# Will this change to a Trainium2 kernel pass its check?

The kernel runs 3 model parts in a row (starcoder3, gmlpb, pe) on the 8 cores of one Trainium2 chip. It is written with Tile and Bass and kept as a source tree under src/, which a build step joins into one file. The check builds it, runs it in the instruction-level simulator with the race detector on, and compares the outputs with a reference. The source before the change passes.

## The change

~~~diff
--- a/src/common/collect.py
+++ b/src/common/collect.py
@@ -2,8 +2,6 @@
     return k.mem["pick"][:, 128 - 16 * t : 128 - 16 * t + rows]
 def shifted(k, count, shift, rows):
     return k.mem["wide"][0:count, 128 - shift : 128 - shift + rows]
-def row_pick(k, row, rows):
-    return k.mem["ident"][:, row : row + 1].to_broadcast([128, rows])
 def add_parts(k, bank, received, rows, extra):
     psum = k.bank(bank)[0:rows, :]
     pairs = [(picker(k, t, rows), part) for t, part in enumerate(received)] + extra
--- a/src/common/setup.py
+++ b/src/common/setup.py
@@ -21,8 +21,6 @@
     with section(k, "matrices"):
         k.pool.memset(m["ones"][:], 1.0)
         k.pool.memset(m["vec_rows1"][:], 0.0)
-        for which in range(2):
-            k.pool.memset(m[f"sc_bias{which}"][:], 0.0)
         consts.half_turn(k, m["half_turn"][:])
         consts.causal_mask(k, m["causal"][:])
         consts.window_mask(k, m["window"][:])
--- a/src/gmlpb/layer.py
+++ b/src/gmlpb/layer.py
@@ -4,6 +4,7 @@
 from src.common.setup import turn_vectors
 from src.gmlpb import features, loads, positions, rows
 from src.gmlpb.config import ROWS, TILES
+from src.pe import layer as pe_layer
 from src.pe.config import SCALE
 def vectors(k):
     with section(k, "gm_vectors"):
@@ -41,6 +42,8 @@
         k.rest.send(meet, others)
         for one in outputs:
             one.send(meet)
+    if b:
+        pe_layer.loads_all(k)
     rows.collect(k, b, x, out)
 def run(k):
     m = k.mem
--- a/src/pe/layer.py
+++ b/src/pe/layer.py
@@ -19,7 +19,6 @@
         meet.gather_turned(m["pe_h"][:], m["pe_h_own"])
         k.rest.send(meet, range(4, 5))
         y1.send(meet)
-    loads_all(k)
     enter.tables(k)
     for one in (*before, y1):
         one.write()
--- a/src/starcoder3/down.py
+++ b/src/starcoder3/down.py
@@ -1,6 +1,5 @@
 from src.common.collect import add_parts, shifted
 from src.starcoder3.config import A, B, CHUNKS, COLS, P, ROWS, UP_BLOCKS
-from src.starcoder3.residual import bias
 def group(k, parts, t, j, ready=None):
     m, chunk = k.mem, A if t < B.first else B
     hid, at = m[f"sc_hid{chunk.name}"], P * (t - chunk.first)
@@ -17,7 +16,7 @@
     m, cols = k.mem, slice(0, 512)
     received = [m[f"sc_low_recv{t}"][:] for t in range(5)]
     residual = [(shifted(k, c.rows, 16 * c.first, ROWS), m[f"sc_x1{c.name}"][:, cols]) for c in CHUNKS]
-    psum, summed = add_parts(k, bank, received, ROWS, [bias(k, 1, 0, ROWS)] + residual)
+    psum, summed = add_parts(k, bank, received, ROWS, residual)
     k.DVE.wait(summed)
     return k.DVE.mark(k.dve.tensor_copy(m["sc_y0"][:], psum))
 def high_rows(k, chunk, j, banks, on_act):
@@ -25,7 +24,7 @@
     x1 = m[f"sc_x1{chunk.name}"]
     received = [m[f"sc_high_recv{t}"][:, 512 * (j - 1) : 512 * j] for t in chunk.tiles]
     residual = m["ident"][0:rows, 0:rows], x1[:, cols]
-    psum, summed = add_parts(k, bank, received, rows, [bias(k, 1, j, rows), residual])
+    psum, summed = add_parts(k, bank, received, rows, [residual])
     line, copy = (k.ACT, k.act.copy) if on_act else (k.DVE, k.dve.tensor_copy)
     line.wait(summed)
     point = line.mark(copy(x1[:, cols], psum))
--- a/src/starcoder3/kv.py
+++ b/src/starcoder3/kv.py
@@ -6,7 +6,7 @@
     m = k.mem
     with section(k, "sc_kv"):
         psum = k.bank(PSUM)[0:ROWS, :]
-        k.pe.matmul(psum, m["ones"][96:97, 0:ROWS], m["sc_bias0"][96:97, 0:512], start=True, stop=False)
+        k.pe.matmul(psum, m["ones"][0:1, 0:ROWS], m["sc_bias_kv"][:], start=True, stop=False)
         for kt, (g, i) in enumerate(group_of(GROUPS)):
             for which, name in enumerate("kv"):
                 w, out = m[f"sc_w{name}{kt // 6}"][:, kt % 6, :], psum[:, 256 * which : 256 * which + 256]
--- a/src/starcoder3/layer.py
+++ b/src/starcoder3/layer.py
@@ -10,9 +10,8 @@
 from src.starcoder3.config import A, B, COLS, TILES, UP_BLOCKS
 def first_loads(k):
     k.stream.send([loads.rows(k)])
-    k.side_stream.send([loads.affine(k), loads.vectors(k), loads.rotation(k), *loads.bias_rows(k)])
-    k.stream.send([load for g in range(4) for load in loads.w_kv(k, g)])
-    k.stream.send([loads.w_q(k, g) for g in range(4)] + loads.residual(k))
+    k.side_stream.send([loads.affine(k), loads.vectors(k), loads.rotation(k), loads.bias_kv(k)])
+    k.stream.send([load for g in range(4) for load in loads.w_kv(k, g)] + [loads.w_q(k, 0)])
 def other_vectors(k):
     name, dmas = k.vec.loads(1, gm_loads.vectors(k) + pe_loads.vectors(k))
     dmas += k.vec.own_loads(1, gm_loads.own_vectors(k), GM_BLOCKS, GM_OWN)
@@ -23,6 +22,8 @@
         ln1.affine(k)
         ln1.run(k)
         ln1.send(k, meet)
+        k.stream.hold(["sc_h0"])
+        k.stream.send([loads.w_q(k, g) for g in range(1, 4)] + loads.residual(k))
         ln1.vectors(k)
         ln1.tables(k)
         kv.run(k)
@@ -30,6 +31,8 @@
     k.stream.hold(["sc_h3"])
     k.stream.send([loads.w_o(k, h) for h in range(3)] + [loads.w_up(k, g) for g in range(4)])
     other_vectors(k)
+    for c in (A, B):
+        residual.add_bias(k, c, "b_o")
     q.run(k)
     k.stream.send([loads.w_down(k, b) for b in range(3)])
 def attention(k):
@@ -38,41 +41,44 @@
     with meeting(k, outs) as meet:
         woven.run("sc_att0", 10)
         attend.send(k, meet, [0, 1])
-        woven.run("sc_att1", 3)
-        attend.send(k, meet, [2])
+        woven.run("sc_att1", 2)
         def sum_piece(mixed, j):
             residual.piece_stats(k, A, j, residual.collect_piece(k, A, j, woven.banks))
         woven.extra = [lambda mixed, j=j: sum_piece(mixed, j) for j in range(COLS)]
         woven.run("sc_att2", 3)
+        residual.norm(k, A)
+        woven.run("sc_att3", 1)
         with section(k, "sc_turnA"):
-            n, scaled = residual.norm(k, A)
-            turns, parts = Ring([2, 3]), Parts(k, Ring([6, 7]), ("act",))
-            for j in range(COLS):
-                if j == 2:
-                    residual.turn(k, A, n, scaled, turns, (1,))
+            scaled = residual.scale(k, A)
+            turns, parts = Ring([1, 2, 3]), Parts(k, Ring([6, 7]), ("act",))
+            attend.project(k, parts, TILES - 1, 0)
+            residual.turn(k, A, scaled, turns)
+            for j in range(1, COLS):
                 attend.project(k, parts, TILES - 1, j)
             turns.over(k)
             parts.banks.over(k)
         meet.gather_turned(m["sc_h2A"][:], m["sc_h2A_own"])
-        attend.send(k, meet, [3, 4])
+        attend.send(k, meet, range(2, TILES))
+        residual.add_bias(k, A, "b_down")
         gm_layer.vectors(k)
         hidden_a(k)
         meet.gather_turned(m["sc_h2B"][:], m["sc_h2B_own"])
+        residual.add_bias(k, B, "b_down")
 def hidden_a(k):
     with section(k, "sc_upA0"):
         banks, sums = Ring([4, 5, 6, 7]), Ring([0, 1])
-        for b in range(2):
+        for b in range(3):
             up.block(k, A, b, banks)
         for j in range(COLS):
             residual.piece_stats(k, B, j, residual.collect_piece(k, B, j, sums))
-        for b in range(2, 4):
-            up.block(k, A, b, banks)
         banks.over(k)
         sums.over(k)
+    residual.norm(k, B)
     with section(k, "sc_upA1"):
-        turns, banks = Ring([2, 3]), Ring([4, 5, 6, 7])
-        n, scaled = residual.norm(k, B)
-        residual.turn(k, B, n, scaled, turns, (1,))
+        turns, banks = Ring([1, 2, 3]), Ring([4, 5, 6, 7])
+        scaled = residual.scale(k, B)
+        up.block(k, A, 3, banks)
+        residual.turn(k, B, scaled, turns)
         for b in range(4, UP_BLOCKS):
             up.block(k, A, b, banks)
         turns.over(k)
--- a/src/starcoder3/ln1.py
+++ b/src/starcoder3/ln1.py
@@ -5,16 +5,17 @@
 from src.starcoder3.config import GROUPS, KT, P, SCALE, TILES, TOKENS
 def run(k):
     m = k.mem
+    with section(k, "sc_stats"):
+        small = m["small"]
+        stats, mv = small[:, 0:36].rearrange("p (n s) -> p n s", s=6), small[:, 48:50]
+        row_stats(k, m["sc_x"][:], stats, mv)
     with section(k, "sc_ln1"):
-        x, n, small = m["sc_x"], m["sc_n"], m["small"]
-        mv = small[:, 48:50]
-        rstd = row_stats(k, x[:], small[:, 0:36].rearrange("p (n s) -> p n s", s=6), mv)
-        scaled = center_scale(k, n[:], x[:], mv, rstd, pieces=4)
-        banks, first = Ring(range(4)), 0
+        n, banks, first = m["sc_n"], Ring(range(4)), 0
+        scaled = center_scale(k, n[:], m["sc_x"][:], m["small"][:, 48:50], None, pieces=2)
         for g, blocks in enumerate(GROUPS):
             gain, bias = (lambda b: k.affine("g_a", b)), (lambda b: k.affine("b_a", b))
             own, view = m[f"sc_h_own{g}"], n[:].rearrange("r (p k) -> r k p", k=KT)
-            point = turn_rows(k, own, view, range(first, first + blocks), scaled, gain, bias, banks, on_act=g == 1)
+            point = turn_rows(k, own, view, range(first, first + blocks), scaled, gain, bias, banks, on_act=g in (1, 3))
             k.over(point, f"sc_h_own{g}")
             first += blocks
         banks.over(k)
--- a/src/starcoder3/loads.py
+++ b/src/starcoder3/loads.py
@@ -17,15 +17,9 @@
 def rotation(k):
     out = k.mem["sc_rot_raw"]
     return "sc_rot_raw", [(out[:, i], k.ins["starcoder3_" + n].rearrange("(p i) d -> p i d", p=P)) for i, n in enumerate(("cos", "sin"))]
-def bias_rows(k):
-    loads = []
-    for which, name in enumerate(("b_o", "b_down")):
-        out = k.mem[f"sc_bias{which}"]
-        loads.append((f"sc_bias{which}", [(out[0:96:32, :], k.ins["starcoder3_" + name].rearrange("(i f) -> i f", i=3))]))
-    for i, name in enumerate(("b_k", "b_v")):
-        row = k.ins["starcoder3_" + name][0:256].unsqueeze(0)
-        loads[0][1].append((k.mem["sc_bias0"][96:97, 256 * i : 256 * i + 256], row))
-    return loads
+def bias_kv(k):
+    out = k.mem["sc_bias_kv"]
+    return "sc_bias_kv", [(out[:, 256 * i : 256 * i + 256], k.ins["starcoder3_" + n][:].unsqueeze(0)) for i, n in enumerate(("b_k", "b_v"))]
 def w_kv(k, g):
     return [whole(k, f"sc_w{n}{g}", tiles(k.ins["starcoder3_w_" + n])[:, 6 * g : 6 * g + 6, :]) for n in "kv"]
 def w_q(k, g):
--- a/src/starcoder3/plan.py
+++ b/src/starcoder3/plan.py
@@ -9,8 +9,7 @@
     for i, c in enumerate(CHUNKS):
         at(f"sc_x1{c.name}", [c.rows, WIDTH], BF16, s + 6144 * i, ("start", "end"))
     s += 12288
-    at("sc_bias0", [128, 1024], BF16, s, ("start", "sc_collectA"))
-    at("sc_bias1", [128, 1024], BF16, s + 2048, ("start", "end"))
+    at("sc_bias_kv", [1, 512], BF16, s, ("start", "sc_kv"))
     places = {"bias0": s, "att": s + 4096, "mix": s + 16640, "h2own": s + 20480, "end": s + 24320}
     attention(at, places)
     at("sc_h2A_own", [128, KT, A.rows], BF16, places["h2own"], ("sc_collectA", "sc_upA"))
--- a/src/starcoder3/residual.py
+++ b/src/starcoder3/residual.py
@@ -1,15 +1,17 @@
-from src.common.collect import add_parts, row_pick
+from src.common.collect import add_parts
+from src.common.kern import OP
 from src.common.norm_rows import center_scale, inverse_root
+from src.common.order import section
 from src.common.spread import turn_rows
-from src.starcoder3.config import COLS, KT
-def bias(k, which, col, rows):
-    half = 512 * (col % 2)
-    return row_pick(k, 32 * (col // 2), rows), k.mem[f"sc_bias{which}"][:, half : half + 512]
+from src.starcoder3.config import KT, WIDTH
+def add_bias(k, chunk, name):
+    x1, row = k.mem[f"sc_x1{chunk.name}"], k.ins["starcoder3_" + name][:].unsqueeze(0)
+    k.pool.dma_start(out=x1[:], in_=row.to_broadcast([chunk.rows, WIDTH]), accum_op=OP.add, max_dma_last_dim=3072)
 def collect_piece(k, chunk, j, banks):
     m, rows, cols, bank = k.mem, chunk.rows, slice(512 * j, 512 * j + 512), banks.take(k.PE)
     x1 = m[f"sc_x1{chunk.name}"]
     received = [m[f"sc_recv{t}"][:, cols] for t in chunk.tiles]
-    psum, summed = add_parts(k, bank, received, rows, [bias(k, 0, j, rows), (m["ident"][0:rows, 0:rows], x1[:, cols])])
+    psum, summed = add_parts(k, bank, received, rows, [(m["ident"][0:rows, 0:rows], x1[:, cols])])
     k.ACT.wait(summed)
     point = k.ACT.mark(k.act.copy(x1[:, cols], psum))
     banks.free(point)
@@ -19,20 +21,20 @@
     k.DVE.wait(ready)
     return k.DVE.mark(k.dve.bn_stats(stats[0 : chunk.rows], x1[:, 512 * j : 512 * j + 512]))
 def norm(k, chunk):
-    m, small, rows = k.mem, k.mem["small"], chunk.rows
-    x1, n, mv = m[f"sc_x1{chunk.name}"], m[f"sc_n2{chunk.name}"], small[:, 50:52]
-    k.DVE.wait_own()
-    k.DVE.mark(k.dve.bn_aggr(mv[:rows, :], small[:rows, 0:36].rearrange("p (n s) -> p n s", s=6)))
-    k.DVE.wait_own()
-    rstd = inverse_root(k, mv[:rows, 1:2])
-    return n, center_scale(k, n[:], x1[:], mv, rstd, pieces=3)
-def turn(k, chunk, n, ready, banks, act_groups=()):
-    own, last = k.mem[f"sc_h2{chunk.name}_own"], {}
-    for g in range(3):
-        blocks = range(8 * g, 8 * g + 8)
-        gain, bias_ = (lambda b: k.affine("g_m", b)), (lambda b: k.affine("b_m", b))
-        piece = own[:, 8 * g : 8 * g + 8, :]
-        point = turn_rows(k, piece, n[:].rearrange("r (p k) -> r k p", k=KT), blocks, ready, gain, bias_, banks, g in act_groups)
+    rows, mv = chunk.rows, k.mem["small"][:, 50:52]
+    with section(k, f"sc_norm{chunk.name}"):
+        k.DVE.mark(k.dve.bn_aggr(mv[:rows, :], k.mem["small"][:rows, 0:36].rearrange("p (n s) -> p n s", s=6)))
+        k.DVE.wait_own()
+        inverse_root(k, mv[:rows, 1:2])
+def scale(k, chunk):
+    x1, n, mv = k.mem[f"sc_x1{chunk.name}"], k.mem[f"sc_n2{chunk.name}"], k.mem["small"][:, 50:52]
+    return center_scale(k, n[:], x1[:], mv, None, pieces=3)
+def turn(k, chunk, ready, banks):
+    own, n, last = k.mem[f"sc_h2{chunk.name}_own"], k.mem[f"sc_n2{chunk.name}"], {}
+    gain, bias = (lambda b: k.affine("g_m", b)), (lambda b: k.affine("b_m", b))
+    for g, (first, blocks) in enumerate(((0, 7), (7, 10), (17, 7))):
+        piece, view = own[:, first : first + blocks, :], n[:].rearrange("r (p k) -> r k p", k=KT)
+        point = turn_rows(k, piece, view, range(first, first + blocks), ready, gain, bias, banks, g == 1)
         last[point[0]] = point
     k.over(list(last.values()), f"sc_h2{chunk.name}_own")
 
~~~

## Review

The change moves the starcoder3 biases b_o and b_down from matmul terms to accumulating DMAs on k.pool (b_k and b_v stay a matmul term), moves weight loads and splits norm sections. This listing asks which files src/ holds.

~~~text
$ wc -l src/*
    1 src/NAME
  206 src/build.py
   27 src/common/arena.py
   54 src/common/attention.py
   12 src/common/collect.py
   28 src/common/consts.py
   40 src/common/exchange.py
   15 src/common/flip.py
   40 src/common/kern.py
   26 src/common/norm_rows.py
   47 src/common/order.py
   21 src/common/parts.py
   11 src/common/root.py
   25 src/common/rope.py
   12 src/common/rows.py
   41 src/common/setup.py
   11 src/common/softmax.py
   10 src/common/spread.py
   22 src/common/stream.py
   29 src/common/vectors.py
   33 src/common/weave.py
    6 src/gmlpb/config.py
   73 src/gmlpb/features.py
   50 src/gmlpb/layer.py
   35 src/gmlpb/loads.py
   39 src/gmlpb/plan.py
   39 src/gmlpb/positions.py
   25 src/gmlpb/rows.py
    7 src/main.py
   42 src/pe/attend.py
    8 src/pe/config.py
   32 src/pe/enter.py
   58 src/pe/layer.py
   21 src/pe/loads.py
   24 src/pe/mlp.py
   30 src/pe/owned.py
   39 src/pe/plan.py
   38 src/pe/qkv.py
   28 src/schedule.py
   19 src/shards.py
    3 src/stages.py
   49 src/starcoder3/attend.py
   21 src/starcoder3/config.py
   34 src/starcoder3/down.py
   32 src/starcoder3/kv.py
  103 src/starcoder3/layer.py
   41 src/starcoder3/ln1.py
   44 src/starcoder3/loads.py
   74 src/starcoder3/plan.py
   40 src/starcoder3/q.py
   37 src/starcoder3/residual.py
   48 src/starcoder3/rest.py
   14 src/starcoder3/up.py
 1864 total
~~~

src/starcoder3/residual.py holds norm and turn. This read asks what those functions waited for before the change.

~~~text
$ cat -n src/starcoder3/residual.py | sed -n '1,37p'
1	from src.common.collect import add_parts, row_pick
2	from src.common.norm_rows import center_scale, inverse_root
3	from src.common.spread import turn_rows
4	from src.starcoder3.config import COLS, KT
5	def bias(k, which, col, rows):
6	    half = 512 * (col % 2)
7	    return row_pick(k, 32 * (col // 2), rows), k.mem[f"sc_bias{which}"][:, half : half + 512]
8	def collect_piece(k, chunk, j, banks):
9	    m, rows, cols, bank = k.mem, chunk.rows, slice(512 * j, 512 * j + 512), banks.take(k.PE)
10	    x1 = m[f"sc_x1{chunk.name}"]
11	    received = [m[f"sc_recv{t}"][:, cols] for t in chunk.tiles]
12	    psum, summed = add_parts(k, bank, received, rows, [bias(k, 0, j, rows), (m["ident"][0:rows, 0:rows], x1[:, cols])])
13	    k.ACT.wait(summed)
14	    point = k.ACT.mark(k.act.copy(x1[:, cols], psum))
15	    banks.free(point)
16	    return point
17	def piece_stats(k, chunk, j, ready):
18	    stats, x1 = k.mem["small"][:, 6 * j : 6 * j + 6], k.mem[f"sc_x1{chunk.name}"]
19	    k.DVE.wait(ready)
20	    return k.DVE.mark(k.dve.bn_stats(stats[0 : chunk.rows], x1[:, 512 * j : 512 * j + 512]))
21	def norm(k, chunk):
22	    m, small, rows = k.mem, k.mem["small"], chunk.rows
23	    x1, n, mv = m[f"sc_x1{chunk.name}"], m[f"sc_n2{chunk.name}"], small[:, 50:52]
24	    k.DVE.wait_own()
25	    k.DVE.mark(k.dve.bn_aggr(mv[:rows, :], small[:rows, 0:36].rearrange("p (n s) -> p n s", s=6)))
26	    k.DVE.wait_own()
27	    rstd = inverse_root(k, mv[:rows, 1:2])
28	    return n, center_scale(k, n[:], x1[:], mv, rstd, pieces=3)
29	def turn(k, chunk, n, ready, banks, act_groups=()):
30	    own, last = k.mem[f"sc_h2{chunk.name}_own"], {}
31	    for g in range(3):
32	        blocks = range(8 * g, 8 * g + 8)
33	        gain, bias_ = (lambda b: k.affine("g_m", b)), (lambda b: k.affine("b_m", b))
34	        piece = own[:, 8 * g : 8 * g + 8, :]
35	        point = turn_rows(k, piece, n[:].rearrange("r (p k) -> r k p", k=KT), blocks, ready, gain, bias_, banks, g in act_groups)
36	        last[point[0]] = point
37	    k.over(list(last.values()), f"sc_h2{chunk.name}_own")
~~~

This read asks where src/starcoder3/plan.py places sc_bias, sc_x1, sc_n2, sc_h2 and the neighbours, and for which life.

~~~text
$ cat -n src/starcoder3/plan.py | sed -n '1,74p'
1	from src.common.kern import BF16, F32
2	from src.starcoder3.config import A, CHUNKS, COLS, GROUPS, HEADS, KT, ROWS, TILES, TOKENS, UP_BLOCKS, WIDTH
3	SLOT = 6144
4	RA, RB, RC, RD, RE, RF, S = 0, 31232, 61952, 92672, 129536, 147968, 166400
5	def place(k, s):
6	    at = k.mem.place
7	    weights(at)
8	    first_norm(at)
9	    for i, c in enumerate(CHUNKS):
10	        at(f"sc_x1{c.name}", [c.rows, WIDTH], BF16, s + 6144 * i, ("start", "end"))
11	    s += 12288
12	    at("sc_bias0", [128, 1024], BF16, s, ("start", "sc_collectA"))
13	    at("sc_bias1", [128, 1024], BF16, s + 2048, ("start", "end"))
14	    places = {"bias0": s, "att": s + 4096, "mix": s + 16640, "h2own": s + 20480, "end": s + 24320}
15	    attention(at, places)
16	    at("sc_h2A_own", [128, KT, A.rows], BF16, places["h2own"], ("sc_collectA", "sc_upA"))
17	    at("sc_h2B_own", [128, KT, 48], BF16, places["h2own"] + 1536, ("sc_collectA", "sc_upA"))
18	    at("sc_hidA", [128, UP_BLOCKS, 256], BF16, places["att"], ("sc_upA", "gm_1"))
19	    at("sc_hidB", [128, UP_BLOCKS, 384], BF16, places["att"] + 3072, ("sc_upA", "gm_1"))
20	    at("sc_n2A", [A.rows, WIDTH], BF16, RB, ("sc_collectA", "sc_collectA"))
21	    at("sc_n2B", [48, WIDTH], BF16, RB + SLOT, ("sc_collectA", "sc_upA"))
22	    at("sc_h2A", [128, 8, KT, A.rows], BF16, RA, ("sc_collectA", "sc_upA"))
23	    at("sc_h2B", [128, 8, KT, 48], BF16, RA + 12800, ("sc_collectA", "sc_upB"))
24	    for t in range(TILES):
25	        at(f"sc_part{t}", [128, WIDTH], BF16, RB + SLOT * t, ("sc_att", "sc_att" if t < 2 else "sc_collectA"))
26	        at(f"sc_recv{t}", [128, WIDTH], BF16, RC + SLOT * t, ("sc_att", "sc_collectA"))
27	        at(f"sc_low_part{t}", [128, 512], BF16, RB + SLOT * t, ("sc_upB", "gm_0"))
28	        at(f"sc_low_recv{t}", [128, 512], BF16, RC + SLOT * t, ("sc_upA", "gm_0"))
29	        at(f"sc_high_part{t}", [128, 512 * (COLS - 1)], BF16, RB + SLOT * t + 1024, (("sc_upB", "sc_upB", "gm_1", "gm_1", "gm_1")[t], "pe_in"))
30	        at(f"sc_high_recv{t}", [128, 512 * (COLS - 1)], BF16, RD + 5120 * t, ("gm_0", "end"))
31	    at("sc_affine", [128, 4, KT], F32, places["end"] + 2560, ("start", "sc_upA"))
32	    at("vec_rows1", [128, 128], BF16, places["end"] + 2944, ("start", "sc_upA"))
33	    at("sc_affine_raw", [128, 4, KT], BF16, RC + 4 * SLOT + 1280, ("start", "sc_ln1"))
34	    at("sc_y0", [ROWS, 512], BF16, places["end"], ("gm_0", "end"))
35	    return places
36	def weights(at):
37	    for g in range(4):
38	        at(f"sc_wk{g}", [128, 6, 256], BF16, RB + SLOT * g, ("start", "sc_kv"))
39	        at(f"sc_wv{g}", [128, 6, 256], BF16, RB + SLOT * g + 3072, ("start", "sc_kv"))
40	        at(f"sc_wq{g}", [128, 6, 384], BF16, RE + 4608 * g, ("start", "sc_q"))
41	        at(f"sc_wup{g}", [128, 6, 768], BF16, RD + 9216 * g, ("start", "sc_upB"))
42	    for h in range(HEADS):
43	        at(f"sc_wo{h}", [128, WIDTH], BF16, RF + SLOT * h, ("start", "sc_collectA"))
44	    for b in range(UP_BLOCKS):
45	        base, first = (RE, "sc_att") if b < 3 else (RF, "sc_upA")
46	        at(f"sc_wdown{b}", [128, WIDTH], BF16, base + SLOT * (b % 3), (first, "gm_1"))
47	def first_norm(at):
48	    at("sc_x", [ROWS, WIDTH], BF16, RC, ("start", "sc_ln1"))
49	    at("sc_n", [ROWS, WIDTH], BF16, RC + SLOT, ("start", "sc_ln1"))
50	    own, all_ = RC + 2 * SLOT, RA
51	    for g, n in enumerate(GROUPS):
52	        at(f"sc_h_own{g}", [128, n, ROWS], BF16, own, ("start", "sc_kv"))
53	        at(f"sc_h{g}", [128, 8, n, ROWS], BF16, all_, ("start", "sc_q"))
54	        own, all_ = own + 160 * n, all_ + 1280 * n
55	    at("sc_k_rows", [ROWS, 256], BF16, RC + 2 * SLOT + 3840, ("start", "sc_kv"))
56	    at("sc_k_dup", [128, 8, ROWS], BF16, RC + 2 * SLOT + 4352, ("start", "sc_kv"))
57	    at("sc_v_dup", [ROWS, 8, 128], BF16, RC + 3 * SLOT, ("start", "sc_kv"))
58	    at("sc_rot_raw", [128, 2, TILES, 64], BF16, RC + 3 * SLOT + 2048, ("start", "sc_ln1"))
59	    at("vec_rows0", [128, 128], BF16, RC + 3 * SLOT + 4608, ("start", "sc_q"))
60	    at("sc_k_raw", [128, 8, ROWS], BF16, RC + 4 * SLOT, ("start", "sc_q"))
61	def attention(at, places):
62	    s = places["att"]
63	    at("sc_q", [128, HEADS, TOKENS], BF16, s, ("sc_q", "sc_att"))
64	    at("sc_kT", [128, TOKENS], BF16, s + 3840, ("sc_q", "sc_att"))
65	    at("sc_v", [128, TILES, 128], BF16, s + 5120, ("sc_kv", "sc_att"))
66	    for i in range(3):
67	        at(f"sc_p{i}", [128, 512], BF16, s + 6400 + 1024 * i, ("sc_att", "sc_att"))
68	        at(f"sc_pT{i}", [128, 512], BF16, s + 9472 + 1024 * i, ("sc_att", "sc_att"))
69	        at(f"sc_raw{i}", [128, 384], BF16, s + 6400 + 768 * i, ("sc_q", "sc_q"))
70	    for i in range(4):
71	        at(f"sc_turn{i}", [128, 384], BF16, s + 8704 + 768 * i, ("sc_q", "sc_q"))
72	    at("sc_mix", [128, HEADS, TOKENS], BF16, places["mix"], ("sc_att", "sc_collectA"))
73	    at("sc_cos", [128, TOKENS], BF16, places["h2own"], ("start", "sc_q"))
74	    at("sc_sin", [128, TOKENS], BF16, places["h2own"] + 1280, ("start", "sc_q"))
~~~

The changed attention function projects inside sc_turnA and sends later. This read asks how src/starcoder3/attend.py weaves its steps and which banks it holds.

~~~text
$ cat -n src/starcoder3/attend.py | sed -n '1,49p'
1	from src.common.attention import Attention, Tile
2	from src.common.order import Ring
3	from src.common.parts import Parts
4	from src.common.weave import run as run_woven
5	from src.common.weave import weave
6	from src.starcoder3.config import COLS, HEADS, P, TILES, WINDOW_TILES
7	OUT = (4, 5)
8	def query_tile(k, t, head):
9	    m, first = k.mem, max(0, t - WINDOW_TILES + 1)
10	    n, bank = t - first + 1, OUT[t % 2]
11	    return Tile(
12	        query=lambda: m["sc_q"][:, head, P * t : P * t + P],
13	        keys=lambda: m["sc_kT"][:, P * first : P * t + P],
14	        masks=[(n - 1, "causal")] + ([(0, "window")] if n == WINDOW_TILES else []),
15	        value=lambda j: m["sc_v"][:, first + j, :],
16	        n=n,
17	        out=lambda: k.bank(bank)[:, P * head : P * head + P],
18	        bank=bank,
19	        last=head == HEADS - 1,
20	    )
21	def project(k, parts, t, j, ready=None):
22	    m, cols = k.mem, slice(512 * j, 512 * j + 512)
23	    pairs = [(m["sc_mix"][:, h, P * t : P * t + P], m[f"sc_wo{h}"][:, cols]) for h in range(HEADS)]
24	    parts.group(f"sc_part{t}", m[f"sc_part{t}"][:, cols], pairs, ready)
25	class Woven:
26	    def __init__(self, k):
27	        self.k, self.extra = k, []
28	        weights, turned = Ring([f"sc_p{i}" for i in range(3)]), Ring([f"sc_pT{i}" for i in range(3)])
29	        self.att = Attention(k, Ring([0, 1]), weights, turned, Ring([2, 3]), k.mem["small"])
30	        self.banks = Ring([6, 7])
31	        self.parts = Parts(k, self.banks)
32	        steps = [query_tile(k, t, head) for t in range(TILES) for head in range(HEADS)]
33	        self.it = weave(k, self.att, steps, HEADS, self.mixed_out, self.pieces)
34	    def pieces(self, i):
35	        late = i - HEADS - 1
36	        if late < 0:
37	            return []
38	        t, first = late // HEADS, 2 * (late % HEADS)
39	        work = [lambda mixed, j=j: project(self.k, self.parts, t, j, mixed[t]) for j in (first, first + 1)]
40	        return work + [self.extra.pop(0) for _ in range(min(2, len(self.extra)))]
41	    def mixed_out(self, t):
42	        psum = self.k.bank(OUT[t % 2])[:, 0 : P * HEADS].rearrange("q (h t) -> q h t", h=HEADS)
43	        return self.k.mem["sc_mix"][:, :, P * t : P * t + P], psum
44	    def run(self, name, iterations):
45	        run_woven(self.k, name, self.att, self.banks, iterations, self.it)
46	def send(k, meet, tiles):
47	    for t in tiles:
48	        meet.scatter_rows(k.mem[f"sc_recv{t}"][:], k.mem[f"sc_part{t}"][:])
49	assert COLS == 6
~~~

Plan and stream lines rest on the order in which layers and streams are built. This read asks in what order src/schedule.py runs the layers and with which engine and depth it builds each stream.

~~~text
$ cat -n src/schedule.py | sed -n '1,28p'
1	from src.common import setup
2	from src.common.stream import Stream
3	from src.common.vectors import Vectors
4	from src.gmlpb import layer as gm_layer
5	from src.gmlpb import plan as gm_plan
6	from src.pe import layer as pe_layer
7	from src.pe import plan as pe_plan
8	from src.starcoder3 import layer, plan
9	from src.starcoder3.rest import Rest
10	def run(k):
11	    places = plan.place(k, setup.place(k, plan.S))
12	    gm_plan.place(k, places)
13	    pe_plan.place(k, places)
14	    k.vec = Vectors(k)
15	    k.stream, k.side_stream = Stream(k, "sp", k.sp, 12), Stream(k, "act", k.act, 5)
16	    with k.tc.manual_schedule():
17	        program(k)
18	GAPS = {"upA": 5, "gm_norm": 2, "gm_h": 3, "gm_stats": 2, "gm_mix": 0, "gm_parts": 3}
19	GAPS |= {"pe_h": 5, "pe_parts": 5, "pe_h2": 0}
20	def program(k):
21	    k.rest = Rest(k, GAPS)
22	    setup.matrices(k)
23	    layer.first_loads(k)
24	    layer.queries(k)
25	    layer.attention(k)
26	    layer.mlp(k)
27	    low = gm_layer.run(k)
28	    pe_layer.run(k, [low])
~~~

The change calls pe_layer.loads_all inside the second half of src/gmlpb/layer.py. This read asks which gmlpb sections still read their tiles after that place, above all rows.collect.

~~~text
$ cat -n src/gmlpb/layer.py | sed -n '1,50p'
1	from src.common.exchange import meeting
2	from src.common.order import section
3	from src.common.root import Output
4	from src.common.setup import turn_vectors
5	from src.gmlpb import features, loads, positions, rows
6	from src.gmlpb.config import ROWS, TILES
7	from src.pe.config import SCALE
8	def vectors(k):
9	    with section(k, "gm_vectors"):
10	        turn_vectors(k, 1, 5, scaled=[("pe_b_q", SCALE)])
11	def weights(k):
12	    for b in range(2):
13	        k.stream.send(loads.w_in(k, b) + loads.w_out(k, b) + [loads.positions(k, b)])
14	    k.stream.send(loads.late_biases(k))
15	def prepare(k, b):
16	    positions.permute(k, b)
17	    positions.transpose(k, b)
18	    positions.constants(k, b)
19	def block(k, b, x, out, outputs):
20	    m, others = k.mem, range(2 * b, 2 * b + 2)
21	    outs = [m["gm_h"][:], m["gm_allstats"][:]] + [m[f"gm_recv{t}"][:] for t in range(TILES)]
22	    with meeting(k, outs + k.rest.buffers(others) + [one.all[:] for one in outputs]) as meet:
23	        k.rest.fill("gm_norm")
24	        rows.norm(k, b, x)
25	        meet.gather(m["gm_h"][:], m["gm_h_own"][:], "R q b t -> S q b R t")
26	        k.rest.fill("gm_h")
27	        features.gates(k, b)
28	        stats = m["gm_stats"][:].rearrange("p t s -> p (t s)")
29	        meet.gather(m["gm_allstats"][:].rearrange("p c t s -> p c (t s)"), stats, "R p f -> S p R f")
30	        features.values(k, b)
31	        if b == 0:
32	            prepare(k, 1)
33	        k.rest.fill("gm_stats")
34	        features.normalize(k, b)
35	        k.rest.fill("gm_mix")
36	        features.mix(k, b)
37	        features.output(k, b)
38	        for t in range(TILES):
39	            meet.scatter_rows(m[f"gm_recv{t}"][:], m[f"gm_part{t}"][:])
40	        k.rest.fill("gm_parts")
41	        k.rest.send(meet, others)
42	        for one in outputs:
43	            one.send(meet)
44	    rows.collect(k, b, x, out)
45	def run(k):
46	    m = k.mem
47	    low = Output(k, "y0_low", lambda t: m["sc_y0"][16 * t : 16 * t + 16, :], 512, k.outs[0][:, 0:512], range(5))
48	    block(k, 0, lambda: m["sc_y0"][0:ROWS, :], "gm_x", [low])
49	    block(k, 1, lambda: m["gm_x"][:], "gm_y", [])
50	    return low
~~~

The tiles that loads_all fills have their bytes placed in src/pe/plan.py. This read asks at which offsets and for which lives those tiles lie, to compare them with the gmlpb tiles.

~~~text
$ cat -n src/pe/plan.py | sed -n '1,39p'
1	from src.common.kern import BF16, F32
2	from src.pe.config import COLS, KT, ROWS, TILES, TOKENS, UP_BLOCKS, WIDTH
3	from src.starcoder3.plan import RA, RC, RD, RE, RF
4	def place(k, places):
5	    at, s = k.mem.place, places["att"]
6	    at("pe_wqkv", [128, KT, 384], BF16, RE, ("pe_in", "pe_in"))
7	    at("pe_wo", [128, 1, WIDTH], BF16, RE + 6144, ("pe_in", "pe_att"))
8	    at("pe_wup", [128, KT, 512], BF16, RE + 8192, ("pe_in", "pe_mlp"))
9	    at("pe_wdown", [128, UP_BLOCKS, WIDTH], BF16, RF, ("pe_in", "pe_mlp"))
10	    at("pe_scales", [ROWS, 2, WIDTH], BF16, RF + 8192, ("pe_in", "pe_mlp"))
11	    at("pe_bias", [33, WIDTH], BF16, RF + 12288, ("pe_in", "pe_mlp"))
12	    at("pe_rot_raw", [128, 2, TILES, 32], BF16, RF + 14336, ("pe_in", "pe_in"))
13	    at("pe_rot_wide", [128, 2, TILES, 128], BF16, RF + 14720, ("pe_in", "pe_in"))
14	    at("pe_cos", [128, TOKENS], BF16, RF + 16256, ("pe_in", "pe_in"))
15	    at("pe_sin", [128, TOKENS], BF16, RF + 17024, ("pe_in", "pe_in"))
16	    at("pe_n", [ROWS, 512], BF16, places["h2own"], ("pe_in", "pe_in"))
17	    at("pe_h_own", [128, KT, ROWS], BF16, places["h2own"] + 1024, ("pe_in", "pe_in"))
18	    at("pe_h2_own", [128, KT, ROWS], BF16, places["h2own"] + 1792, ("pe_mid", "pe_mid"))
19	    at("pe_h", [128, 8, KT, ROWS], BF16, RA, ("pe_in", "pe_in"))
20	    at("pe_h2", [128, 8, KT, ROWS], BF16, RA + 6144, ("pe_mid", "pe_mlp"))
21	    at("pe_q", [128, TOKENS], BF16, s, ("pe_in", "pe_att"))
22	    at("pe_k", [128, TOKENS], BF16, s + 768, ("pe_in", "pe_att"))
23	    at("pe_v", [128, TILES, 128], BF16, s + 1536, ("pe_in", "pe_att"))
24	    for i in range(3):
25	        at(f"pe_raw{i}", [128, TOKENS], BF16, s + 2304 + 768 * i, ("pe_in", "pe_in"))
26	        at(f"pe_p{i}", [128, TOKENS], BF16, s + 7680 + 768 * i, ("pe_att", "pe_att"))
27	        at(f"pe_pT{i}", [128, TOKENS], BF16, s + 9984 + 768 * i, ("pe_att", "pe_att"))
28	    for i in range(4):
29	        at(f"pe_turn{i}", [128, TOKENS], BF16, s + 4608 + 768 * i, ("pe_in", "pe_in"))
30	    at("pe_mix", [128, TOKENS], BF16, places["mix"], ("pe_att", "pe_att"))
31	    for t in range(TILES):
32	        at(f"pe_part{t}", [128, WIDTH], BF16, RA + 12800 + 2048 * t, ("pe_att", "pe_mlp"))
33	        at(f"pe_recv{t}", [128, WIDTH], BF16, RA + 18944 + 2048 * t, ("pe_att", "pe_mlp"))
34	    at("pe_x4", [ROWS, WIDTH], F32, RA + 25088, ("pe_mid", "pe_mlp"))
35	    at("pe_t", [ROWS, WIDTH], F32, RD + 25600, ("pe_mid", "pe_mlp"))
36	    at("pe_n2", [ROWS, WIDTH], BF16, RD + 29696, ("pe_mid", "pe_mid"))
37	    at("pe_hid", [128, UP_BLOCKS, TOKENS], BF16, places["mix"] + 768, ("pe_mlp", "pe_mlp"))
38	    at("pe_y", [ROWS, WIDTH], BF16, RD + 31744, ("pe_mlp", "end"))
39	    assert COLS == 2 and RC
~~~

The woven attention shares the tile small with the norm of residual.py. This read asks which columns of small the attention of src/common/attention.py writes, and which banks and waits it uses.

~~~text
$ cat -n src/common/attention.py | sed -n '1,54p'
1	from src.common.flip import flip
2	from src.common.softmax import exponent, scale_rows
3	class Tile:
4	    def __init__(self, query, keys, masks, value, n, out, bank, last):
5	        self.query, self.keys, self.masks, self.value, self.n = query, keys, masks, value, n
6	        self.out, self.bank, self.last = out, bank, last
7	class Attention:
8	    def __init__(self, k, scores, weights, turned, banks, small):
9	        self.k, self.scores, self.weights, self.turned, self.banks, self.small = k, scores, weights, turned, banks, small
10	        self.count, self.out_credit = 0, {}
11	    def begin(self, tile):
12	        k, width, keys = self.k, 128 * tile.n, tile.keys()
13	        scores = k.bank(self.scores.take(k.PE))[:, 0:width]
14	        view = scores if len(keys.shape) == 2 else scores.rearrange("q (t c p) -> q t c p", c=8, p=16)
15	        last = k.pe.matmul(view, tile.query(), keys, start=True, stop=not tile.masks)
16	        for i, (at, mask) in enumerate(tile.masks):
17	            cols = scores[:, 128 * at : 128 * at + 128]
18	            last = k.pe.matmul(cols, k.mem["ident"][:], k.mem[mask][:], start=False, stop=i == len(tile.masks) - 1)
19	        tile.slot, at = self.count % len(self.weights.buffers), 2 * (self.count % 8)
20	        self.count += 1
21	        top, tile.total = self.small[:, at : at + 1], lambda: self.small[:, at + 1 : at + 2]
22	        free = self.weights.credit[tile.slot]
23	        tile.exp = exponent(k, self.p(tile), scores, top, tile.total(), k.PE.mark(last), free)
24	        self.scores.free(tile.exp)
25	    def p(self, tile):
26	        return self.k.mem[self.weights.buffers[tile.slot]][:, 0 : 128 * tile.n]
27	    def middle(self, tile):
28	        tile.scaled = scale_rows(self.k, self.p(tile), tile.total(), tile.exp)
29	    def turn(self, tile, on_act):
30	        k, p = self.k, self.p(tile)
31	        bank = self.banks.take(k.PE)
32	        k.PE.wait(tile.scaled)
33	        blocks = [p[:, 128 * j : 128 * j + 128] for j in range(tile.n)]
34	        view, turned = flip(k, bank, blocks, k.mem["ident"][:], 128)
35	        self.weights.credit[tile.slot] = turned
36	        line, copy = (k.ACT, k.act.copy) if on_act else (k.DVE, k.dve.tensor_copy)
37	        tile.turned = self.turned.take(line)
38	        tile.turned_at = self.turned.at
39	        line.wait(turned)
40	        tile.ready = line.mark(copy(self.pT(tile), view))
41	        self.banks.free(tile.ready)
42	    def pT(self, tile):
43	        return self.k.mem[tile.turned][:, 0 : 128 * tile.n].rearrange("p (n w) -> p n w", w=128)
44	    def product(self, tile):
45	        k, pT = self.k, self.pT(tile)
46	        k.PE.wait(tile.ready, self.out_credit.get(tile.bank))
47	        for j in range(tile.n):
48	            last = k.pe.matmul(tile.out(), tile.value(j), pT[:, j, :], start=j == 0, stop=j == tile.n - 1)
49	        tile.done = k.PE.mark(last)
50	        self.turned.credit[tile.turned_at] = tile.done
51	        return tile.done
52	    def over(self):
53	        for ring in (self.scores, self.weights, self.turned, self.banks):
54	            ring.over(self.k)
~~~

Woven.run hands sections to src/common/weave.py, and the change cuts 10, 3 and 3 steps into 10, 2, 3 and 1. This read asks what a section boundary there ends and carries over.

~~~text
$ cat -n src/common/weave.py | sed -n '1,33p'
1	from src.common.order import section
2	def weave(k, att, steps, heads, mixed_out, pieces, act_turns=lambda i: i % 3 == 2):
3	    mixed = {}
4	    for i, tile in enumerate(steps + [None]):
5	        work = list(pieces(i))
6	        for following in ([steps[0]] if i == 0 else []) + steps[i + 1 : i + 2]:
7	            att.begin(following)
8	        if tile:
9	            att.middle(tile)
10	        for piece in work[: len(work) // 2]:
11	            piece(mixed)
12	        if tile:
13	            att.turn(tile, act_turns(i))
14	        for piece in work[len(work) // 2 :]:
15	            piece(mixed)
16	        if i:
17	            before = steps[i - 1]
18	            done = att.product(before)
19	            if before.last:
20	                u = (i - 1) // heads
21	                out, psum = mixed_out(u)
22	                k.ACT.wait(done)
23	                mixed[u] = att.out_credit[before.bank] = k.ACT.mark(k.act.copy(out, psum))
24	        yield i
25	    return mixed
26	def run(k, name, att, banks, iterations, it):
27	    with section(k, name):
28	        for _ in range(iterations):
29	            next(it)
30	        att.over()
31	        banks.over(k)
32	        for bank, point in att.out_credit.items():
33	            k.over(point, bank)
~~~

weave.py calls pieces first, then begin of step i+1, middle, turn; attention.py puts top in column 2*(count mod 8) of small and total in the next, among the columns that piece_stats writes from 6j on. This read asks which engine reads total, after which wait.

~~~text
$ cat -n src/common/softmax.py | sed -n '1,11p'
1	from src.common.kern import ACT, AX, OP
2	def exponent(k, out, scores, top, total, ready, free):
3	    k.DVE.wait(ready)
4	    peak = k.DVE.mark(k.dve.tensor_reduce(top, scores, AX.X, OP.max, negate=True))
5	    k.ACT.wait(peak, free)
6	    return k.ACT.mark(k.act.activation(out, scores, ACT.Exp, bias=top, scale=1.0, accum_out=total))
7	def scale_rows(k, out, total, ready):
8	    k.DVE.wait(ready)
9	    k.DVE.mark(k.dve.reciprocal(total, total))
10	    k.DVE.wait_own()
11	    return k.DVE.mark(k.dve.tensor_scalar(out, out, total, None, OP.mult))
~~~

For the moved loads_all, the fills at RE and RF must not meet tiles that gmlpb or the rest still reads. plan.py places sc_wdown in RE and RF until gm_1, and rest fills with them. This read asks at which fill gaps src/starcoder3/rest.py reads the down weights and the x1 tiles.

~~~text
$ cat -n src/starcoder3/rest.py | sed -n '1,48p'
1	from src.common.order import Ring, section
2	from src.common.parts import Parts
3	from src.common.root import Output
4	from src.starcoder3 import down
5	from src.starcoder3.config import A, B, COLS, TILES
6	PIECES = COLS - 1
7	class Rest:
8	    def __init__(self, k, gaps):
9	        self.k, self.gaps, self.made, self.sent, self.summed, self.turn = k, gaps, 0, 0, 0, 0
10	    def fill(self, gap):
11	        n = self.gaps[gap]
12	        if not n:
13	            return
14	        k, groups = self.k, range(self.made, min(self.made + n, PIECES * TILES))
15	        if not groups:
16	            return self.sums(n)
17	        self.turn += 1
18	        with section(k, f"sc_rest{self.turn}"):
19	            parts = Parts(k, Ring([6, 7]), ("act",))
20	            for g in groups:
21	                down.group(k, parts, g // PIECES, 1 + g % PIECES)
22	            parts.banks.over(k)
23	        self.made = groups.stop
24	    def buffers(self, tiles):
25	        return [self.k.mem[f"sc_high_recv{t}"][:] for t in tiles]
26	    def send(self, meet, tiles):
27	        assert tiles.stop * PIECES <= self.made
28	        down.send(self.k, meet, "high", tiles)
29	        self.sent = tiles.stop
30	    def sums(self, n):
31	        k, last = self.k, PIECES if self.sent < TILES else 2 * PIECES
32	        steps = range(self.summed, min(self.summed + n, last))
33	        if not steps or self.sent < A.n:
34	            return
35	        with section(k, f"sc_sums{self.summed}"):
36	            banks = Ring([6, 7])
37	            for i in steps:
38	                down.high_rows(k, (A, B)[i // PIECES], 1 + i % PIECES, banks, i % 2)
39	            banks.over(k)
40	        self.summed = steps.stop
41	    def output(self, tiles):
42	        k = self.k
43	        chunk = A if tiles.start < B.first else B
44	        def rows(t):
45	            first = 16 * (t - chunk.first)
46	            return k.mem[f"sc_x1{chunk.name}"][first : first + 16, :]
47	        out = k.outs[0][128 * tiles.start : 128 * tiles.stop, 512:]
48	        return Output(k, f"y0_high{tiles.start}", rows, 512 * COLS, out, tiles, 512)
~~~

The fills reach 5+2*(2+3+2+3)=25 groups from src/schedule.py line 18. This read asks which gm tiles of src/gmlpb/plan.py lie in RE or RF, where loads_all now writes before rows.collect.

~~~text
$ cat -n src/gmlpb/plan.py | sed -n '1,39p'
1	from src.common.kern import BF16, F32
2	from src.gmlpb.config import KT, OWN, ROWS, TILES
3	from src.starcoder3.plan import RA, RB, RC, SLOT
4	def place(k, places):
5	    at, end = k.mem.place, places["end"]
6	    for b in range(2):
7	        slot, wide, small = RC + SLOT * b + 1024, RC + SLOT * (2 + b) + 1024, RC + SLOT * 4 + 1024
8	        at(f"gm_wg{b}", [128, KT, OWN], BF16, slot, ("sc_upA", "gm_1"))
9	        at(f"gm_wv{b}", [128, KT, OWN], BF16, slot + 1536, ("sc_upA", "gm_1"))
10	        at(f"gm_wout{b}0", [128, 512], BF16, slot + 3072, ("sc_upA", "gm_1"))
11	        at(f"gm_wout{b}1", [64, 512], BF16, slot + 4096, ("sc_upA", "gm_1"))
12	        at(f"gm_wposT{b}", [128, TILES, 512], BF16, wide, ("sc_upA", "gm_1"))
13	        at(f"gm_c{b}1", [64, 512], BF16, wide + 4096, ("sc_upA", "gm_1"))
14	        at(f"gm_c{b}0", [128, 512], BF16, small + 1024 * b, ("sc_upA", "gm_1"))
15	        at(f"gm_rowsum{b}", [1, 512], BF16, small + 2048 + 1024 * b, ("sc_upA", "gm_1"))
16	        at(f"gm_wpos{b}", [128, TILES, 512], BF16, RB + SLOT * (3 + b) + 1024, ("sc_upA", "sc_upB" if b == 0 else "gm_0"))
17	    for b in range(2):
18	        at(f"gm_bg{b}", [1, OWN], BF16, end + 1024 + 384 * b, ("start", "gm_1"))
19	        at(f"gm_bs{b}", [1, OWN], BF16, end + 1792 + 384 * b, ("start", "gm_1"))
20	        at(f"gm_bo{b}", [1, 512], BF16, places["bias0"] + 1024 * b, ("sc_upA", "gm_1"))
21	        at(f"gm_wperm{b}", [128, TILES, 512], BF16, RB + SLOT * (2 + b) + 1024, ("sc_upB" if b == 0 else "gm_0", "gm_0"))
22	        at(f"gm_bp{b}", [1, 512], BF16, RB + SLOT * (3 + b) + 5120, ("sc_upA", "gm_0"))
23	    low, high = RA, RA + 12800
24	    at("gm_h", [128, KT, 8, ROWS], BF16, low, ("gm_0", "gm_1"))
25	    at("gm_v", [128, TILES, OWN], BF16, low + 4096, ("gm_0", "gm_1"))
26	    at("gm_n", [128, TILES, OWN], BF16, low + 5632, ("gm_0", "gm_1"))
27	    at("gm_u0", [128, 512], BF16, low + 7168, ("gm_0", "gm_1"))
28	    at("gm_u1", [64, 512], BF16, low + 8192, ("gm_0", "gm_1"))
29	    at("gm_z0", [128, 512], BF16, low + 9216, ("gm_0", "gm_1"))
30	    at("gm_z1", [64, 512], BF16, low + 10240, ("gm_0", "gm_1"))
31	    at("gm_stats", [128, TILES, 6], F32, low + 11264, ("gm_0", "gm_1"))
32	    at("gm_allstats", [128, 8, TILES, 6], F32, low + 11360, ("gm_0", "gm_1"))
33	    at("gm_x", [ROWS, 512], F32, high, ("gm_0", "gm_1"))
34	    at("gm_rows_n", [ROWS, 512], BF16, high + 2048, ("gm_0", "gm_1"))
35	    at("gm_h_own", [128, KT, ROWS], BF16, high + 3072, ("gm_0", "gm_1"))
36	    for t in range(TILES):
37	        at(f"gm_part{t}", [128, 512], BF16, high + 3584 + 1024 * t, ("gm_0", "gm_1"))
38	        at(f"gm_recv{t}", [128, 512], BF16, high + 7680 + 1024 * t, ("gm_0", "gm_1"))
39	    at("gm_y", [ROWS, 512], BF16, high + 16384, ("gm_1", "end"))
~~~

Plan of gmlpb showed no gm tile in RE or RF, so loads_all meets none there. The collision in small remains. The question is whether bn_stats on DVE and reciprocal on DVE, with no wait for bn_stats between, are reported as a race or run through to wrong values.

## Verdict

1. The change cuts sc_att1 from 3 iterations to 2 (layer.py 41), so woven.extra is set before iteration 12, not 13. attend.py line 40 pops two extras per iteration, so stats j=0 and 1 run at 12, j=2 and 3 at 13.
2. attention.py line 19 gives tile i columns 2*(i mod 8) and the next. Tile 13 has total in column 11, tile 14 in 13. piece_stats writes 6j to 6j+5: j=1 covers 11, j=2 covers 13.
3. Before, j=1 ran at iteration 13 after middle(13), j=2 at 14 after middle(14) (weave.py 8 to 15).
4. Now begin(13) and the j=1 bn_stats both run at iteration 12, and middle(13) reads column 11 at 13. scale_rows (softmax.py 8 to 9) waits for the older ACT exponent alone; no DVE wait_own covers bn_stats. The same holds for tile 14. The overwritten total is wrong too.
5. Moved loads_all: gmlpb/plan.py places no tile in RE or RF; 25 fill groups are made before it. That closes the moved loads_all.
6. Open: the hold on sc_h0, the accumulating DMA and the detector's rule for one engine. A data race is likely; wrong values is the alternative.

Forecast: data race.

## The check

~~~text
tile_stack_starcoder3_gmlpb_pe.py: 51 modules, 1709 lines
E   concourse.bass_interp.WorkerRaceCondition: Worker process crashed during simulation: 1 (exit code 1), 2 (exit code 1), 3 (exit code 1), 4 (exit code 1), 5 (exit code 1), 6 (exit code 1), 7 (exit code 1), 8 (exit code 1)
E   Worker 1 raised bass_rust.RaceCondition: Single-core race (core 0)
E   READ(timed_kernel/small_106) without proper synchronization with prior op WRITE(timed_kernel/small_106) which is DVE instruction #108, but this READ is only synchronized with DVE instructions through #105.
E   Prior Instruction I-1400 : DVE BNStats wait:S[act_line]>=55 out=[dt.float32@timed_kernel/small_106_set+6:[[64, 32], [1, 6]]] in=[dt.bfloat16@timed_kernel/sc_x1A_149_set+512:[[3072, 32], [1, 512]]]  update:S[dve_line]++1 layer=timed_kernel
E   Current Instruction I-1415 : DVE Reciprocal wait:S[act_line]>=52 out=[dt.float32@timed_kernel/small_106_set+11:[[64, 128], [1, 1]]] in=[dt.float32@timed_kernel/small_106_set+11:[[64, 128], [1, 1]]]  update:S[dve_line]++1 layer=timed_kernel
E   Prior WRITE AP: PhysicalAccessPattern(ap=[[64, 32], [1, 6]], offset=6, dtype=dt.float32, dynamic_ap_info=None, memref='timed_kernel/small_106', memsetref='timed_kernel/small_106_set', shape_register=None, bass_ap=None)
E   Current READ AP: PhysicalAccessPattern(ap=[[64, 128], [1, 1]], offset=11, dtype=dt.float32, dynamic_ap_info=None, memref='timed_kernel/small_106', memsetref='timed_kernel/small_106_set', shape_register=None, bass_ap=None)
E   Shadow view of prior WRITE:756
E   Shadow view of current READ:577
E   Prior Instruction Traceback:
E     File "test_sim_stack_starcoder3_gmlpb_pe.py", line 1161, in test_tile_stack_starcoder3_gmlpb_pe
E       _rtest()
E     File "test_sim_stack_starcoder3_gmlpb_pe.py", line 867, in test_tile_stack_starcoder3_gmlpb_pe
E       _ret = tile_stack_starcoder3_gmlpb_pe_kernel(tc, ins, outs)
E     File "src/main.py:7, in tile_stack_starcoder3_gmlpb_pe_kernel
E       schedule__run(common_kern__Kern(tc, ins, outs))
E     File "src/schedule.py:17, in schedule__run
E       schedule__program(k)
E     File "src/schedule.py:25, in schedule__program
E       starcoder3_layer__attention(k)
E     File "src/starcoder3/layer.py:48, in starcoder3_layer__attention
E       woven.run("sc_att2", 3)
E     File "src/starcoder3/attend.py:45, in run
E       common_weave__run(self.k, name, self.att, self.banks, iterations, self.it)
E     File "src/common/weave.py:29, in common_weave__run
E       next(it)
E     File "src/common/weave.py:15, in common_weave__weave
E       piece(mixed)
E     File "src/starcoder3/layer.py:47, in <lambda>
E       woven.extra = [lambda mixed, j=j: sum_piece(mixed, j) for j in range(starcoder3_config__COLS)]
E     File "src/starcoder3/layer.py:46, in sum_piece
E       starcoder3_residual__piece_stats(k, starcoder3_config__A, j, starcoder3_residual__collect_piece(k, starcoder3_config__A, j, woven.banks))
E     File "src/starcoder3/residual.py:22, in starcoder3_residual__piece_stats
E       return k.DVE.mark(k.dve.bn_stats(stats[0 : chunk.rows], x1[:, 512 * j : 512 * j + 512]))
E   Current Instruction Traceback:
E     File "test_sim_stack_starcoder3_gmlpb_pe.py", line 1161, in test_tile_stack_starcoder3_gmlpb_pe
E       _rtest()
E     File "test_sim_stack_starcoder3_gmlpb_pe.py", line 867, in test_tile_stack_starcoder3_gmlpb_pe
E       _ret = tile_stack_starcoder3_gmlpb_pe_kernel(tc, ins, outs)
E     File "src/main.py:7, in tile_stack_starcoder3_gmlpb_pe_kernel
...
E     File "src/common/softmax.py:9, in common_softmax__scale_rows
E       k.DVE.mark(k.dve.reciprocal(total, total))
E   caused by RuntimeError: in instruction I-1415: OpDebugInfo(OpDebugInfoData { op_name: None, tensorizer_id: None, filename: Some("tile_stack_starcoder3_gmlpb_pe.py"), lineno: Some(705), bass_funcname: Some("common_softmax__scale_rows"), kernel_name: Some("test_tile_stack_starcoder3_gmlpb_pe:timed_kernel"), 
E   (The other workers' errors are in this exception's `raised`, and on stderr.)
1 failed
~~~

## Finding the cause

The output answers that the pair is a race: BNStats at column 6 and Reciprocal at column 11 of small, synchronized with DVE through #105 while #108 wrote. This grep asks which lines of src/ use small, to find columns free of the attention.

~~~text
$ grep -rnE small src
src/starcoder3/attend.py:29:        self.att = Attention(k, Ring([0, 1]), weights, turned, Ring([2, 3]), k.mem["small"])
src/starcoder3/ln1.py:9:        small = m["small"]
src/starcoder3/ln1.py:10:        stats, mv = small[:, 0:36].rearrange("p (n s) -> p n s", s=6), small[:, 48:50]
src/starcoder3/ln1.py:14:        scaled = center_scale(k, n[:], m["sc_x"][:], m["small"][:, 48:50], None, pieces=2)
src/starcoder3/residual.py:20:    stats, x1 = k.mem["small"][:, 6 * j : 6 * j + 6], k.mem[f"sc_x1{chunk.name}"]
src/starcoder3/residual.py:24:    rows, mv = chunk.rows, k.mem["small"][:, 50:52]
src/starcoder3/residual.py:26:        k.DVE.mark(k.dve.bn_aggr(mv[:rows, :], k.mem["small"][:rows, 0:36].rearrange("p (n s) -> p n s", s=6)))
src/starcoder3/residual.py:30:    x1, n, mv = k.mem[f"sc_x1{chunk.name}"], k.mem[f"sc_n2{chunk.name}"], k.mem["small"][:, 50:52]
src/pe/owned.py:19:    m, small = k.mem, k.mem["small"]
src/pe/owned.py:20:    mv, last = small[:, 50:52], {}
src/pe/owned.py:21:    rstd = row_stats(k, m["pe_x4"][:], small[:, 12:24].rearrange("p (n s) -> p n s", s=6), mv, ready)
src/pe/enter.py:8:        small, y = m["small"], m["gm_y"][0:ROWS, :]
src/pe/enter.py:9:        mv = small[:, 48:50]
src/pe/enter.py:10:        rstd = row_stats(k, y, small[:, 0:6].rearrange("p (n s) -> p n s", s=6), mv)
src/pe/attend.py:23:    att, banks = Attention(k, Ring([0, 1]), weights, turned, Ring([2, 3]), m["small"]), Ring([6, 7])
src/common/setup.py:13:    at("small", [128, 64], F32, offset + 1024, ("start", "end"))
src/common/attention.py:8:    def __init__(self, k, scores, weights, turned, banks, small):
src/common/attention.py:9:        self.k, self.scores, self.weights, self.turned, self.banks, self.small = k, scores, weights, turned, banks, small
src/common/attention.py:21:        top, tile.total = self.small[:, at : at + 1], lambda: self.small[:, at + 1 : at + 2]
src/gmlpb/rows.py:10:        small, turns = m["small"], Ring([0])
src/gmlpb/rows.py:11:        mv = small[0:ROWS, 48:50]
src/gmlpb/rows.py:12:        rstd = row_stats(k, x(), small[0:ROWS, 0:6].rearrange("p (n s) -> p n s", s=6), mv)
src/gmlpb/plan.py:7:        slot, wide, small = RC + SLOT * b + 1024, RC + SLOT * (2 + b) + 1024, RC + SLOT * 4 + 1024
src/gmlpb/plan.py:14:        at(f"gm_c{b}0", [128, 512], BF16, small + 1024 * b, ("sc_upA", "gm_1"))
src/gmlpb/plan.py:15:        at(f"gm_rowsum{b}", [1, 512], BF16, small + 2048 + 1024 * b, ("sc_upA", "gm_1"))
src/gmlpb/features.py:35:        mv = m["small"][:, 0 : 2 * TILES].rearrange("p (t s) -> p t s", s=2)
~~~

The source now holds the changed kernel, and the residual functions fix the columns for stats and mv. This read asks for the text of src/starcoder3/residual.py as it stands.

~~~text
$ cat -n src/starcoder3/residual.py | sed -n '1,42p'
1	from src.common.collect import add_parts
2	from src.common.kern import OP
3	from src.common.norm_rows import center_scale, inverse_root
4	from src.common.order import section
5	from src.common.spread import turn_rows
6	from src.starcoder3.config import KT, WIDTH
7	def add_bias(k, chunk, name):
8	    x1, row = k.mem[f"sc_x1{chunk.name}"], k.ins["starcoder3_" + name][:].unsqueeze(0)
9	    k.pool.dma_start(out=x1[:], in_=row.to_broadcast([chunk.rows, WIDTH]), accum_op=OP.add, max_dma_last_dim=3072)
10	def collect_piece(k, chunk, j, banks):
11	    m, rows, cols, bank = k.mem, chunk.rows, slice(512 * j, 512 * j + 512), banks.take(k.PE)
12	    x1 = m[f"sc_x1{chunk.name}"]
13	    received = [m[f"sc_recv{t}"][:, cols] for t in chunk.tiles]
14	    psum, summed = add_parts(k, bank, received, rows, [(m["ident"][0:rows, 0:rows], x1[:, cols])])
15	    k.ACT.wait(summed)
16	    point = k.ACT.mark(k.act.copy(x1[:, cols], psum))
17	    banks.free(point)
18	    return point
19	def piece_stats(k, chunk, j, ready):
20	    stats, x1 = k.mem["small"][:, 6 * j : 6 * j + 6], k.mem[f"sc_x1{chunk.name}"]
21	    k.DVE.wait(ready)
22	    return k.DVE.mark(k.dve.bn_stats(stats[0 : chunk.rows], x1[:, 512 * j : 512 * j + 512]))
23	def norm(k, chunk):
24	    rows, mv = chunk.rows, k.mem["small"][:, 50:52]
25	    with section(k, f"sc_norm{chunk.name}"):
26	        k.DVE.mark(k.dve.bn_aggr(mv[:rows, :], k.mem["small"][:rows, 0:36].rearrange("p (n s) -> p n s", s=6)))
27	        k.DVE.wait_own()
28	        inverse_root(k, mv[:rows, 1:2])
29	def scale(k, chunk):
30	    x1, n, mv = k.mem[f"sc_x1{chunk.name}"], k.mem[f"sc_n2{chunk.name}"], k.mem["small"][:, 50:52]
31	    return center_scale(k, n[:], x1[:], mv, None, pieces=3)
32	def turn(k, chunk, ready, banks):
33	    own, n, last = k.mem[f"sc_h2{chunk.name}_own"], k.mem[f"sc_n2{chunk.name}"], {}
34	    gain, bias = (lambda b: k.affine("g_m", b)), (lambda b: k.affine("b_m", b))
35	    for g, (first, blocks) in enumerate(((0, 7), (7, 10), (17, 7))):
36	        piece, view = own[:, first : first + blocks, :], n[:].rearrange("r (p k) -> r k p", k=KT)
37	        point = turn_rows(k, piece, view, range(first, first + blocks), ready, gain, bias, banks, g == 1)
38	        last[point[0]] = point
39	    k.over(list(last.values()), f"sc_h2{chunk.name}_own")
~~~

The iterations that share small with the stats lie in the attention function. This read asks which sections lie between norm and scale in src/starcoder3/layer.py as changed.

~~~text
$ cat -n src/starcoder3/layer.py | sed -n '36,90p'
36	    q.run(k)
37	    k.stream.send([loads.w_down(k, b) for b in range(3)])
38	def attention(k):
39	    m, woven = k.mem, attend.Woven(k)
40	    outs = [m[f"sc_recv{t}"][:] for t in range(TILES)] + [m["sc_h2A"][:], m["sc_h2B"][:]]
41	    with meeting(k, outs) as meet:
42	        woven.run("sc_att0", 10)
43	        attend.send(k, meet, [0, 1])
44	        woven.run("sc_att1", 2)
45	        def sum_piece(mixed, j):
46	            residual.piece_stats(k, A, j, residual.collect_piece(k, A, j, woven.banks))
47	        woven.extra = [lambda mixed, j=j: sum_piece(mixed, j) for j in range(COLS)]
48	        woven.run("sc_att2", 3)
49	        residual.norm(k, A)
50	        woven.run("sc_att3", 1)
51	        with section(k, "sc_turnA"):
52	            scaled = residual.scale(k, A)
53	            turns, parts = Ring([1, 2, 3]), Parts(k, Ring([6, 7]), ("act",))
54	            attend.project(k, parts, TILES - 1, 0)
55	            residual.turn(k, A, scaled, turns)
56	            for j in range(1, COLS):
57	                attend.project(k, parts, TILES - 1, j)
58	            turns.over(k)
59	            parts.banks.over(k)
60	        meet.gather_turned(m["sc_h2A"][:], m["sc_h2A_own"])
61	        attend.send(k, meet, range(2, TILES))
62	        residual.add_bias(k, A, "b_down")
63	        gm_layer.vectors(k)
64	        hidden_a(k)
65	        meet.gather_turned(m["sc_h2B"][:], m["sc_h2B_own"])
66	        residual.add_bias(k, B, "b_down")
67	def hidden_a(k):
68	    with section(k, "sc_upA0"):
69	        banks, sums = Ring([4, 5, 6, 7]), Ring([0, 1])
70	        for b in range(3):
71	            up.block(k, A, b, banks)
72	        for j in range(COLS):
73	            residual.piece_stats(k, B, j, residual.collect_piece(k, B, j, sums))
74	        banks.over(k)
75	        sums.over(k)
76	    residual.norm(k, B)
77	    with section(k, "sc_upA1"):
78	        turns, banks = Ring([1, 2, 3]), Ring([4, 5, 6, 7])
79	        scaled = residual.scale(k, B)
80	        up.block(k, A, 3, banks)
81	        residual.turn(k, B, scaled, turns)
82	        for b in range(4, UP_BLOCKS):
83	            up.block(k, A, b, banks)
84	        turns.over(k)
85	        banks.over(k)
86	    k.stream.hold(["sc_h2A"])
87	    k.stream.send([loads.w_down(k, b) for b in range(3, UP_BLOCKS)])
88	    gm_layer.weights(k)
89	def low_columns(k, tiles, meet):
90	    with section(k, f"sc_low{tiles[0]}"):
~~~

The grep showed attention.py line 21 in columns 0 to 15 of small and the residual stats in 0 to 35, mv in 50 to 51; setup.py line 13 gives small 64 columns. Stats need 36 columns from 16, ending at 51, and mv 52 and 53. The question is whether the check passes with the two apart.

The message names DVE BNStats I-1400, which writes 6 columns of small from column 6 in residual.py line 22 (piece j=1), and DVE Reciprocal I-1415, which reads column 11 in softmax.py line 9 with a wait on act_line>=52 alone. attention.py line 19 gives tile 13 the columns 10 and 11. The cut from woven.run("sc_att1", 3) to 2 in layer.py line 44 sets woven.extra one iteration early, so pieces 0 and 1 run at iteration 12, after begin(13) has filled column 11 and before middle(13) reads it; piece 2 likewise overwrites column 13 of tile 14. DVE was known through #105, BNStats is #108, and no wait between the two covers it. Besides the race, the total of tile 13 is lost in the 32 rows that BNStats writes.

~~~diff
--- a/src/starcoder3/residual.py
+++ b/src/starcoder3/residual.py
@@ -17,17 +17,17 @@
     banks.free(point)
     return point
 def piece_stats(k, chunk, j, ready):
-    stats, x1 = k.mem["small"][:, 6 * j : 6 * j + 6], k.mem[f"sc_x1{chunk.name}"]
+    stats, x1 = k.mem["small"][:, 16 + 6 * j : 22 + 6 * j], k.mem[f"sc_x1{chunk.name}"]
     k.DVE.wait(ready)
     return k.DVE.mark(k.dve.bn_stats(stats[0 : chunk.rows], x1[:, 512 * j : 512 * j + 512]))
 def norm(k, chunk):
-    rows, mv = chunk.rows, k.mem["small"][:, 50:52]
+    rows, mv = chunk.rows, k.mem["small"][:, 52:54]
     with section(k, f"sc_norm{chunk.name}"):
-        k.DVE.mark(k.dve.bn_aggr(mv[:rows, :], k.mem["small"][:rows, 0:36].rearrange("p (n s) -> p n s", s=6)))
+        k.DVE.mark(k.dve.bn_aggr(mv[:rows, :], k.mem["small"][:rows, 16:52].rearrange("p (n s) -> p n s", s=6)))
         k.DVE.wait_own()
         inverse_root(k, mv[:rows, 1:2])
 def scale(k, chunk):
-    x1, n, mv = k.mem[f"sc_x1{chunk.name}"], k.mem[f"sc_n2{chunk.name}"], k.mem["small"][:, 50:52]
+    x1, n, mv = k.mem[f"sc_x1{chunk.name}"], k.mem[f"sc_n2{chunk.name}"], k.mem["small"][:, 52:54]
     return center_scale(k, n[:], x1[:], mv, None, pieces=3)
 def turn(k, chunk, ready, banks):
     own, n, last = k.mem[f"sc_h2{chunk.name}_own"], k.mem[f"sc_n2{chunk.name}"], {}
~~~

The race on small should be gone, since the stats in columns 16 to 51 and mv in 52 and 53 meet no attention column. The check likely passes; the accumulating bias DMA and the new section boundary before sc_att3 are the places where another fault could still show.

~~~text
tile_stack_starcoder3_gmlpb_pe.py: 51 modules, 1709 lines
Relative error of output 0 in the simulator: 5.283e-03
Relative error of output 1 in the simulator: 7.853e-03
Relative error of output 2 in the simulator: 8.304e-03
1 passed
~~~

The fix was run again with one part left out at a time (lines of the changed kernel):
- src/starcoder3/residual.py:20: needed; without it: E   concourse.bass_interp.WorkerRaceCondition: Worker process crashed during simulation: 1 (exit code 1), 2 (exit code 1), 3 (exit code 1), 4 (exit code 1), 5 (exit code 1), 6 (exit code 1), 7 (exit c
- src/starcoder3/residual.py:24: needed; without it: E   concourse.bass_interp.WorkerFailure: Worker process crashed during simulation: 1 (exit code 1), 2 (exit code 1), 3 (exit code 1), 4 (exit code 1), 5 (exit code 1), 6 (exit code 1), 7 (exit code 1)
- src/starcoder3/residual.py:26: needed; without it: E   concourse.bass_interp.WorkerFailure: Worker process crashed during simulation: 1 (exit code 1), 2 (exit code 1), 3 (exit code 1), 4 (exit code 1), 5 (exit code 1), 6 (exit code 1), 7 (exit code 1)
- src/starcoder3/residual.py:30: needed; without it: E   AssertionError: relative error 2.360592e+02 > 2e-2 in output 0

## Why

In src/starcoder3/layer.py the change shortens sc_att1 from 3 iterations to 2, so the stats pieces start at iteration 12. Piece 1's BNStats writes columns 6 to 11 of small after tile 13's total went into column 11, and before the Reciprocal in src/common/softmax.py reads it. That Reciprocal waits on act_line alone; the check reported a RaceCondition: BNStats is DVE instruction #108, the read synchronized through #105. With stats in columns 16 to 51 and mv in 52 and 53 the check passed; leaving out residual.py line 20 brought back a WorkerRaceCondition, its text cut before any tile name.

Piece 1 between the write of tile 13's total and its Reciprocal failed in shared columns of small and held in separate ones; shared columns held where piece 1 came after that Reciprocal.

Read before the verdict: src/starcoder3/residual.py:1-37, src/starcoder3/plan.py:1-74, src/starcoder3/attend.py:1-49, src/schedule.py:1-28, src/gmlpb/layer.py:1-50, src/pe/plan.py:1-39, src/common/attention.py:1-54, src/common/weave.py:1-33, src/common/softmax.py:1-11, src/starcoder3/rest.py:1-48, src/gmlpb/plan.py:1-39.
